# Will this change to a Trainium2 kernel pass its check?

The kernel runs 3 model parts in a row (starcoder3, gmlpb, pe) on the 8 cores of one Trainium2 chip. It is written with Tile and Bass and kept as a source tree under src/, which a build step joins into one file. The check builds it, runs it in the instruction-level simulator with the race detector on, and compares the outputs with a reference. The source before the change passes.

## The change

~~~diff
--- a/src/gmlp/order.py
+++ b/src/gmlp/order.py
@@ -19,7 +19,7 @@
         if b == 0:
             plan.load_win1(s, (2,), s.m["sv"])
         else:
-            eplan.load(s, ("w_q",), s.m["sv"])
+            eplan.load(s, ("w_o",), s.m["sv"])
         fill(s, 4 if b else 3)
         gate.mix(s, b, big)
         if b == 0:
@@ -31,11 +31,11 @@
         if b == 0:
             down.send_rows(s, 0)
             s.sp.wait(win0_over, (s.pe, s.pe.n))
-            eplan.load(s, ("w_k",), None)
+            eplan.load(s, ("w_k", "w_q"), None)
         x = out
     eplan.load(s, ("w_v",), s.m["gate"])
     gate.send(s, ready[0])
-    eplan.load(s, ("w_o", "w_up", "w_down"), s.m["all1", 0])
-    eplan.load_scales(s)
+    eplan.load(s, ("w_up",), s.m["all1", 0])
+    eplan.load_scale(s, s.els, "ls_a", None)
     s.m["block1_over"] = [(s.pe, s.pe.n), (s.dve, s.dve.n), (s.act, s.act.n)]
 
--- a/src/pe/mlp.py
+++ b/src/pe/mlp.py
@@ -44,7 +44,7 @@
     dve, marks = s.dve, []
     bias = (s.c["ones"][96:97, :48], s.rows_c[96:97, :], s.m["ebd"])
     b, ps, mark = fold_halves(s, s.egot[:48], 48, 512, [s.m["egot", 0], s.m["egot", 1]], ring, bias)
-    dve.wait(mark, s.m["elm"], s.m["ex2s"], *s.m["down_over"])
+    dve.wait(mark, s.m["els_m"], s.m["ex2s"], *s.m["down_over"])
     halves = [slice(512 * j, 512 * j + 512) for j in range(2)]
     for j, js in enumerate(halves):
         marks.append(dve.mark(dve.e.tensor_tensor(s.y2[:, js], ps[64 * j : 64 * j + 48, :], s.elm[:, js], ALU.mult)))
--- a/src/pe/order.py
+++ b/src/pe/order.py
@@ -12,7 +12,6 @@
     enter.normalise(s, [B(i) for i in (1, 2, 3, 4)])
     down.pull(s)
     down.send(s, 3)
-    down.send(s, 4)
     big, small = B(1, 2), B(3, 4)
     sr, tr, mr = B(6, 7), B(3, 4), B(5)
     k, q = qkv.block(s, "w_k", big), qkv.block(s, "w_q", big)
@@ -37,12 +36,15 @@
     s.m["down_over"] = [(s.pe, s.pe.n)]
     down.own_pulled(s)
     down.send_rows(s, 1)
+    down.send(s, 4, after=s.m["emixall"])
+    plan.load(s, ("w_down",), s.m["emixall"])
+    plan.load_scale(s, s.elm, "ls_m", None)
     down.own(s, 3, 0, 80, B(0), s.act)
-    down.own(s, 4, 0, 80, B(0), s.act)
     for t in range(3):
         out.tile(s, t, B(1, 2))
     out.send_stats(s)
     out.send_x2(s, B(3))
+    down.own(s, 4, 0, 80, B(0), s.act)
     down.send_rows(s, 2)
     down.send(s, 5, after=s.m["eh2"])
     out.weight_sums(s, B(4))
--- a/src/pe/out.py
+++ b/src/pe/out.py
@@ -13,7 +13,7 @@
         last = pe.e.matmul(o, lhsT=s.emixall[:, k, t * 128 : (t + 1) * 128], rhs=s.ew["w_o"][:, k], start=False, stop=k == 7)
     done = pe.mark(last)
     slot, d = s.ehn.take(dve)
-    dve.wait(done, s.m["els"], s.m["exown"])
+    dve.wait(done, s.m["els_a"], s.m["exown"])
     m = dve.mark(dve.e.tensor_tensor(d, o, s.els, ALU.mult))
     ring.give(b, m)
     dve.wait(m)
--- a/src/pe/plan.py
+++ b/src/pe/plan.py
@@ -47,9 +47,8 @@
     s.sp.wait(after)
     for n in names:
         s.m["e", n] = s.stream.slices(s.ew[n], rows(s.ins[N + n]), 8)
-def load_scales(s):
-    s.m["els"] = s.stream.load(s.els, s.ins[N + "ls_a"].partition_broadcast(128))
-    s.m["elm"] = s.stream.load(s.elm, s.ins[N + "ls_m"].partition_broadcast(48), s.m["mixall_read"])
+def load_scale(s, out, name, after):
+    s.m["e" + name] = s.stream.load(out, s.ins[N + name].partition_broadcast(out.shape[0]), [after])
 def store_y1(s):
     s.m["out1"] = s.stream.load(s.out1[:, :].rearrange("(i p) f -> p i f", p=128), s.all1, [s.m["all1", 0], s.m["all1", 3]])
 
--- a/src/star/order.py
+++ b/src/star/order.py
@@ -18,24 +18,21 @@
     first.stats(s, 0)
     first.sums_on_act(s, 2)
     first.normalise(s, 0)
+    first.stats(s, 1)
     first.turn(s, 0)
     first.load_rest(s)
-    first.stats(s, 1)
     first.normalise(s, 1)
     first.stats_from_sums(s, 2)
     first.normalise(s, 2)
     first.turn(s, 1)
     first.turn(s, 2)
     qkv.own_weights(s)
-    for raw, o in zip(s.raw_tables, (s.cos, s.sin)):
-        s.m["tables"] = rope.table(s, raw, s.m["tables_raw"], 5, 64, True, s.wide, s.turn_ring, o)
-    first.stats(s, 3)
-    vectors.turn(s, s.turn_ring)
-    qkv.scale_bias(s)
     first.gain(s, 0)
     accs = [B(j).take(s.pe) for j in range(4)]
     for k in range(24):
         qkv.chunk(s, 0, k, accs)
+        if k == 0:
+            first.stats(s, 3)
         if k == 4:
             first.normalise(s, 3)
             first.turn(s, 3)
@@ -43,6 +40,11 @@
         if k == 12:
             first.normalise(s, 4)
             first.turn(s, 4)
+            vectors.turn(s, s.turn_ring)
+            qkv.scale_bias(s)
+        if k == 16:
+            for raw, o in zip(s.raw_tables, (s.cos, s.sin)):
+                s.m["tables"] = rope.table(s, raw, s.m["tables_raw"], 5, 64, True, s.wide, s.turn_ring, o)
     out.load(s, s.pid["sp"])
     up.load(s, 0, 12, [s.m["tables"], s.m["wkv_own"], (s.dve, s.m["xn", 4][1])])
     s.m["rows_gone"] = [(s.dve, s.dve.n), (s.pe, s.pe.n)]
~~~

## Review

The diff replaces load_scales in src/pe/plan.py with load_scale and drops the wait on s.m["mixall_read"] for the tile s.elm. This look, taken from that hunk, asks where els, elm and the ew weights are placed in memory.

~~~text
$ cat -n src/pe/plan.py | sed -n '1,60p'
1	from src.common import softmax
2	from src.common.clock import Ring
3	from src.common.kit import F32, rows
4	from src.common.plan import region
5	from src.pe.config import N, T, D, TILES
6	def place(s):
7	    f, a, c, b = region(s, "F"), region(s, "A"), region(s, "C", 6144), region(s, "B")
8	    s.ew = {n: f.take("e" + n, [128, k, m]) for n, k, m in (("w_k", 8, 128), ("w_q", 8, 128), ("w_v", 8, 128), ("w_o", 8, 128), ("w_up", 8, 512), ("w_down", 4, D))}
9	    s.all1 = c.take("all1", [128, 4, 512])
10	    s.emixall = c.take("emixall", [128, 8, T])
11	    s.els = c.take("els", [128, 128])
12	    s.ehT, s.eh2, s.ex2s = a.take("ehT", [128, 8, T]), a.take("eh2", [128, 8, T]), a.take("ex2s", [48, 8, 128])
13	    s.eq, s.ek, s.evT = (a.take(n, [128, T]) for n in ("eq", "ek", "evT"))
14	    s.ev = a.take("ev", [128, TILES, 128])
15	    s.exn = Ring([a.take(f"exn{i}", [128, 512]) for i in range(3)])
16	    s.epT = Ring([a.take(f"epT{i}", [128, TILES, T]) for i in range(2)])
17	    s.e_soft = softmax.rings(a, "esm", T)
18	    s.emix, s.ehown = a.take("emix", [128, T]), a.take("ehown", [128, T])
19	    s.ex2, s.exown = a.take("ex2", [128, TILES, 128]), a.take("exown", [128, TILES, 128])
20	    s.ehid = a.take("ehid", [128, 4, T])
21	    s.ehn = Ring([a.take(f"ehn{i}", [128, 128]) for i in range(2)])
22	    s.ejunk = region(s, "F", 24 * 1024 + 1792).take("ejunk", [128, 128])
23	    s.epart, s.egot, s.y2 = b.take("epart", [128, TILES, D]), b.take("egot", [128, 8, D]), b.take("y2", [48, D])
24	    s.elm = region(s, "E", 28672).take("elm", [48, D])
25	    s.ebo = region(s, "F", 24 * 1024 + 1536).take("ebo", [1, 128])
26	    s.all2 = s.nc.dram_tensor("all2", [T, D], s.y2.dtype)
27	    s.out1 = s.nc.dram_tensor("out1", [512, 512], s.y2.dtype)
28	    g = region(s, "G", 2304, 4864)
29	    s.ecos, s.esin = g.take("ecos", [128, T]), g.take("esin", [128, T])
30	    s.eraw = [g.take(f"eraw{i}", [128, TILES, 32]) for i in range(2)]
31	    q = region(s, "G", s.xown_byte, s.xown_byte + 4096)
32	    r = region(s, "G", s.xown_byte + 8192, s.q_byte)
33	    s.ewide = Ring([r.take("ewide0", [128, TILES, 128])])
34	    s.e_rope = [Ring([x.take(f"erope_{n}{i}", [128, T]) for i in range(2)]) for n, x in zip("sab", (q, q, r))]
35	    s.est, s.egot_st, s.etot = q.take("est", [128, TILES, 2], F32), q.take("egot_st", [128, 8, TILES, 2], F32), q.take("etot", [128, TILES, 2], F32)
36	    s.etmp = Ring([region(s, "A", 3072 * i).take(f"etmp{i}", [128, 2, T], F32) for i in range(2)])
37	    s.espread = region(s, "A", 17408).take("espread", [128, 2, T], F32)
38	    s.egb, s.egw, s.evals = q.take("egb", [128, 8, 2]), q.take("egw", [128, 4, 2], F32), q.take("evals", [128, TILES, 2], F32)
39	    s.ehilo, s.erows = q.take("ehilo", [128, TILES, 2, 2]), region(s, "A", 14336).take("erows", [2, 2, T])
40	    s.esmall, s.eln = q.take("esmall", [128, 4, TILES], F32), q.take("eln", [128, TILES, 8], F32)
41	def load_early(s, after):
42	    st, ins = s.stream, s.ins
43	    s.m["etab"] = [st.load(r, ins[N + n].rearrange("(p t) w -> p t w", p=128), after) for n, r in zip(("cos", "sin"), s.eraw)]
44	    s.m["ebo"] = st.load(s.ebo, ins[N + "b_o"].unsqueeze(0))
45	    s.m["ebd"] = st.load(s.rows_c[96:97, :], ins[N + "b_down"].unsqueeze(0))
46	def load(s, names, after):
47	    s.sp.wait(after)
48	    for n in names:
49	        s.m["e", n] = s.stream.slices(s.ew[n], rows(s.ins[N + n]), 8)
50	def load_scales(s):
51	    s.m["els"] = s.stream.load(s.els, s.ins[N + "ls_a"].partition_broadcast(128))
52	    s.m["elm"] = s.stream.load(s.elm, s.ins[N + "ls_m"].partition_broadcast(48), s.m["mixall_read"])
53	def store_y1(s):
54	    s.m["out1"] = s.stream.load(s.out1[:, :].rearrange("(i p) f -> p i f", p=128), s.all1, [s.m["all1", 0], s.m["all1", 3]])
~~~

Lines 6 to 24 show ew taken in order w_k, w_q, w_v, w_o, w_up, w_down from region F, els after all1 and emixall in region C from 6144, and elm in region E at 28672. The other owners of those bytes are not shown yet. This look, from the hunks in src/pe/order.py, asks in which order that block sends and owns down steps 3 and 4, and uses PSUM banks.

~~~text
$ cat -n src/pe/order.py | sed -n '1,70p'
1	from src.common import consts
2	from src.pe import attend, enter, mlp, out, plan, qkv
3	from src.star import down
4	from src.star.order import fill
5	def run(s):
6	    B = s.banks.ring
7	    consts.build_late(s)
8	    qkv.tables(s, B(1, 2))
9	    fill(s, 3)
10	    enter.own_columns(s, s.pid["pool"])
11	    plan.store_y1(s)
12	    enter.normalise(s, [B(i) for i in (1, 2, 3, 4)])
13	    down.pull(s)
14	    down.send(s, 3)
15	    down.send(s, 4)
16	    big, small = B(1, 2), B(3, 4)
17	    sr, tr, mr = B(6, 7), B(3, 4), B(5)
18	    k, q = qkv.block(s, "w_k", big), qkv.block(s, "w_q", big)
19	    qkv.evacuate(s, "w_k", k, big, small)
20	    v = qkv.block(s, "w_v", big)
21	    qkv.evacuate(s, "w_q", q, big, small)
22	    qkv.evacuate(s, "w_v", v, big, small)
23	    for u in range(9):
24	        if u < 6:
25	            attend.scores(s, u, sr)
26	            attend.soften(s, u, sr)
27	        if u == 1:
28	            qkv.turn_v(s, small)
29	        if u in (5, 8):
30	            attend.product(s, (u - 5) // 3, mr)
31	        if 2 <= u < 8:
32	            attend.turn(s, u - 2, tr)
33	        if u in (1, 2):
34	            fill(s, 1)
35	    attend.send(s)
36	    fill(s, 99)
37	    s.m["down_over"] = [(s.pe, s.pe.n)]
38	    down.own_pulled(s)
39	    down.send_rows(s, 1)
40	    down.own(s, 3, 0, 80, B(0), s.act)
41	    down.own(s, 4, 0, 80, B(0), s.act)
42	    for t in range(3):
43	        out.tile(s, t, B(1, 2))
44	    out.send_stats(s)
45	    out.send_x2(s, B(3))
46	    down.send_rows(s, 2)
47	    down.send(s, 5, after=s.m["eh2"])
48	    out.weight_sums(s, B(4))
49	    mlp.up(s, B(1, 2, 3, 4), lambda: out.statistics(s, [B(6), B(7)]))
50	    out.send_residual(s)
51	    mlp.down(s, B(4, 5, 6, 7))
52	    down.own(s, 5, 0, 80, B(0), s.act)
53	    down.send_rows(s, 3)
54	    mlp.own(s, B(1, 2))
~~~

Both hunks in src/pe/plan.py and src/pe/order.py move loads into tiles whose earlier owners are not shown by the placement lines read so far. This look asks which tiles are placed in regions E, F and C across the whole source, and where the marks els, elm, mixall_read and emixall are set or waited for.

~~~text
$ grep -rnE 'region\(s, "[EFC]"|def region|"elm"|"els"|"els_|"mixall_read"|"emixall"|load_scales|"wdown|down_over' src
src/pe/mlp.py:37:            clock.wait(done, *s.m["down_over"])
src/pe/mlp.py:47:    dve.wait(mark, s.m["elm"], s.m["ex2s"], *s.m["down_over"])
src/pe/order.py:37:    s.m["down_over"] = [(s.pe, s.pe.n)]
src/pe/plan.py:7:    f, a, c, b = region(s, "F"), region(s, "A"), region(s, "C", 6144), region(s, "B")
src/pe/plan.py:10:    s.emixall = c.take("emixall", [128, 8, T])
src/pe/plan.py:11:    s.els = c.take("els", [128, 128])
src/pe/plan.py:22:    s.ejunk = region(s, "F", 24 * 1024 + 1792).take("ejunk", [128, 128])
src/pe/plan.py:24:    s.elm = region(s, "E", 28672).take("elm", [48, D])
src/pe/plan.py:25:    s.ebo = region(s, "F", 24 * 1024 + 1536).take("ebo", [1, 128])
src/pe/plan.py:50:def load_scales(s):
src/pe/plan.py:51:    s.m["els"] = s.stream.load(s.els, s.ins[N + "ls_a"].partition_broadcast(128))
src/pe/plan.py:52:    s.m["elm"] = s.stream.load(s.elm, s.ins[N + "ls_m"].partition_broadcast(48), s.m["mixall_read"])
src/pe/attend.py:34:    s.m["emixall"] = s.exchange.gather("emix", s.emixall, s.emix, "R p t -> S p R t", [s.m["emix", h] for h in (0, 1)])
src/pe/out.py:11:    pe.wait(s.m["emixall"])
src/pe/out.py:16:    dve.wait(done, s.m["els"], s.m["exown"])
src/common/plan.py:12:def region(s, span, first=0, last=None):
src/gmlp/order.py:39:    eplan.load_scales(s)
src/gmlp/plan.py:5:    f, c, a = region(s, "F"), region(s, "C", 6144), region(s, "A")
src/star/down.py:9:    e = region(s, "E")
src/star/down.py:11:    s.bd80 = region(s, "E").take("bd80", [80, D])
src/star/down.py:12:    s.part = [region(s, "E", 10240).take("part0", [128, TILES, 512]), one, e.take("part2", [128, TILES, 1536])]
src/star/down.py:13:    s.red = region(s, "E", 25600).take("red", [80, 1024])
src/star/down.py:16:    s.y0 = region(s, "C").take("y0", [80, D])
src/star/down.py:39:    over = (s.m["mixall_read"], s.m.get("x2b"), s.m["part_sent", 0] if g == 2 else None)
src/star/first.py:7:    f, b, d = region(s, "F"), region(s, "B"), region(s, "D")
src/star/order.py:105:    s.m["mixall_read"] = [(s.pe, s.pe.n)]
src/star/order.py:118:    down.load(s, [s.m["h2", 4], *s.m["mixall_read"], *(s.m["acc", 1, j] for j in range(3)), s.m["vT", 1], s.m["kv_read", 1]])
src/star/attend.py:7:    f = region(s, "F")
src/star/attend.py:11:    e = region(s, "E")
src/star/out.py:6:    c, g = region(s, "C"), s.g
src/star/out.py:11:    tail = region(s, "F", 24 * 1024)
~~~

The search showed elm at E 28672 beside src/star/down.py tiles part0, bd80, part2 and red in region E, and mixall_read set at src/star/order.py:105. The block's order puts send 3, send 4 before attend. This look follows down.send and region E into src/star/down.py and asks which bytes its tiles hold and who waits.

~~~text
$ cat -n src/star/down.py | sed -n '1,80p'
1	from src.common.fold import fold
2	from src.common.kit import ALU, rows
3	from src.common.plan import region
4	from src.star.config import N, CHUNKS, TILES, D
5	GROUPS = ((0, 1), (1, 2), (3, 3))
6	ROWS = ((0, 1), (1, 2), (3, 2), (5, 1))
7	def place(s):
8	    s.wd = region(s, "B").take("wd", [128, 6, D])
9	    e = region(s, "E")
10	    one = e.take("part1", [128, TILES, 1024])
11	    s.bd80 = region(s, "E").take("bd80", [80, D])
12	    s.part = [region(s, "E", 10240).take("part0", [128, TILES, 512]), one, e.take("part2", [128, TILES, 1536])]
13	    s.red = region(s, "E", 25600).take("red", [80, 1024])
14	    s.got0 = region(s, "G", s.xown_byte).take("got0", [80, 8, 512])
15	    s.got = region(s, "D").take("got", [80, 8, 1536])
16	    s.y0 = region(s, "C").take("y0", [80, D])
17	    s.all0 = [s.nc.dram_tensor(f"all0_{r}", [640, 512 * n], s.y0.dtype) for r, (_, n) in enumerate(ROWS)]
18	def load(s, after):
19	    s.m["bd80"] = s.stream.load(s.bd80, s.ins[N + "b_down"].partition_broadcast(80), after)
20	    s.m["wd"] = s.stream.slices(s.wd, rows(s.ins[N + "w_down"]), 1)
21	def send_residual(s):
22	    s.m["x2s"] = s.exchange.scatter("x2", s.x2s, s.x2, "R (S p) i f -> S (i p) R f", [s.m["x2", t] for t in range(TILES)])
23	    s.m["residual_sent"] = s.exchange.read
24	def add_bias(s):
25	    x = s.x2s.rearrange("p R f -> p (R f)")
26	    s.dve.wait(s.m["x2s"], s.m["bd80"])
27	    s.m["x2b"] = s.dve.mark(s.dve.e.tensor_tensor(x, x, s.bd80, ALU.add))
28	def partial(s, j, t, ring, clock):
29	    pe = s.pe
30	    g = next(i for i, (f, n) in enumerate(GROUPS) if f <= j < f + n)
31	    at = 512 * (j - GROUPS[g][0])
32	    c = next(i for i, (f, n) in enumerate(CHUNKS) if f <= t < f + n)
33	    b, ps = ring.take(pe)
34	    pe.wait(s.m["hid", c])
35	    for k in range(6):
36	        pe.wait(s.m["wd"][k])
37	        last = pe.e.matmul(ps, lhsT=s.hid[:, k, t * 128 : (t + 1) * 128], rhs=s.wd[:, k, j * 512 : (j + 1) * 512], start=k == 0, stop=k == 5)
38	    done = pe.mark(last)
39	    over = (s.m["mixall_read"], s.m.get("x2b"), s.m["part_sent", 0] if g == 2 else None)
40	    clock.wait(done, *over)
41	    out = s.part[g][:, t, at : at + 512]
42	    mark = clock.mark(clock.e.copy(out, ps) if clock is s.act else clock.e.tensor_copy(out, ps))
43	    ring.give(b, mark)
44	    s.m.setdefault(("partial", g), {})[j, t] = mark
45	def signal(s):
46	    s.m["ready"] = s.exchange.signal("rdy", list(s.m["partial", 1].values()))
47	def pull(s):
48	    s.m["sum"], s.m["part_read"] = s.exchange.pull("dn1", s.red, s.part[1], "R (S p) i f -> S (i p) f", s.m["ready"])
49	def own_pulled(s):
50	    s.dve.wait(s.m["sum"], s.m["x2b"])
51	    x = s.x2s.rearrange("p R f -> p (R f)")
52	    mark = s.dve.mark(s.dve.e.tensor_tensor(s.y0[:, 512:1536], s.red, x[:, 512:1536], ALU.add))
53	    s.m["y0", 1] = s.m["y0", 2] = mark
54	def send(s, j, t0=0, n=TILES, after=None):
55	    g = 2 if j else 0
56	    at = slice(512 * (j - 3), 512 * (j - 2)) if j else slice(0, 512)
57	    got = s.got if j else s.got0
58	    marks = [m for (jj, t), m in s.m["partial", g].items() if jj == j and t0 <= t < t0 + n]
59	    if (j, t0) == (0, 0):
60	        marks.append(s.exchange.signal("free", [s.m["residual_sent"], *s.m["h_read"]]))
61	    mark = s.exchange.scatter(f"dn{j}_{t0}", got[16 * t0 : 16 * (t0 + n), :, at], s.part[g][:, t0 : t0 + n, at], "R (S p) i f -> S (i p) R f", [*marks, after])
62	    s.m.setdefault(("got", j), []).append(mark)
63	    s.m.setdefault(("part_sent", g), []).append(s.exchange.read)
64	def own(s, j, first, last, ring, clock):
65	    js = slice(j * 512, (j + 1) * 512)
66	    got = s.got[:, :, 512 * (j - 3) : 512 * (j - 2)] if j else s.got0
67	    res = (s.c["ident"][:last, :last], s.x2s.rearrange("p R f -> p (R f)")[:last, js], s.m["x2b"])
68	    b, ps, mark = fold(s, got, last, s.m["got", j], ring, [res])
69	    clock.wait(mark)
70	    out, src = s.y0[first:last, js], ps[first:last]
71	    done = clock.mark(clock.e.copy(out, src) if clock is s.act else clock.e.tensor_copy(out, src))
72	    ring.give(b, done)
73	    s.m["folded", j] = mark
74	    s.m["y0", j] = [*s.m.get(("y0", j), []), done]
75	def send_rows(s, r):
76	    f, w = ROWS[r]
77	    out = s.all0[r][:, :].rearrange("(i s p) f -> s i p f", s=8, p=16)
78	    ready = [s.m["y0", j] for j in range(f, f + w)]
79	    s.m["all0", r] = s.exchange.to_root(f"y0_{r}", lambda rank: out[rank], s.y0[:, f * 512 : (f + w) * 512], ready)
~~~

Lines 9 to 13 put part1 first in E, part0 and part2 from 10240 and red from 25600; send at 58 to 63 waits on partial marks and writes got, and appends the read mark to part_sent. This look, from w_o and w_q in the src/gmlp/order.py hunk, asks which gmlp tiles in region F lie under those weights (w_o from 6144, w_q from 2048).

~~~text
$ cat -n src/gmlp/plan.py | sed -n '1,60p'
1	from src.common.kit import BF, F32, rows
2	from src.common.plan import region
3	from src.gmlp.config import N
4	def place(s):
5	    f, c, a = region(s, "F"), region(s, "C", 6144), region(s, "A")
6	    s.win = [f.take("win0", [128, 4, 3072]), a.take("win1", [128, 4, 3072])]
7	    s.wout = [c.take("wout0", [128, 12, 512]), a.take("wout1", [128, 12, 512])]
8	    d = region(s, "D")
9	    s.wpos_raw = d.take("wpos_raw", [128, 4, 512])
10	    old = region(s, "G", s.xown_byte)
11	    s.posT = [old.take(f"posT{b}", [128, 4, 512]) for b in (0, 1)]
12	    s.gX = d.take("gX", [64, 512], F32)
13	    s.gxn, s.ghT = d.take("gxn", [64, 512]), d.take("ghT", [128, 4, 64])
14	    s.uv = d.take("uv", [128, 1536])
15	    s.sv, s.mixed = d.take("sv", [128, 4, 192]), d.take("mixed", [128, 4, 192])
16	    s.gate, s.gpT = d.take("gate", [64, 8, 192]), d.take("gpT", [128, 12, 64])
17	    s.gs = [d.take(f"gs{b}", [128, 192]) for b in (0, 1)]
18	    s.bs = [d.take(f"bs{b}", [128, 192]) for b in (0, 1)]
19	    s.rows_a, s.rows_c = d.take("rows_a", [128, 1024]), region(s, "D", 28672).take("rows_c", [128, 1024])
20	    s.y1 = region(s, "D", 27648).take("y1", [64, 512])
21	    s.gsm, s.gtmp = d.take("gsm", [128, 48], F32), d.take("gtmp", [64, 512], F32)
22	    s.bin_rows, s.bout_rows = [s.rows_a, s.rows_c], [s.rows_a[96:97, :512], s.rows_a[96:97, 512:]]
23	def load_first(s, after):
24	    st, ins = s.stream, s.ins
25	    s.m["win", 0] = st.slices(s.win[0], rows(ins[N + "w_in0"]), 1, after)
26	    s.m["wout", 0] = st.slices(s.wout[0], rows(ins[N + "w_out0"]), 6)
27	def _rows(s, out, b):
28	    return [s.stream.load(out[32 * i : 32 * i + 1, :], b[i * 1024 : (i + 1) * 1024].unsqueeze(0)) for i in range(3)]
29	def load_second(s, up_over, quiet):
30	    st, ins = s.stream, s.ins
31	    s.sp.wait(*up_over)
32	    s.m["bin", 0] = _rows(s, s.rows_a, ins[N + "b_in0"])
33	    s.sp.wait(*quiet)
34	    s.m["wpos", 0] = st.load(s.wpos_raw, rows(ins[N + "w_pos0"]))
35	    s.m["bout"] = [st.load(s.bout_rows[b], ins[N + f"b_out{b}"].unsqueeze(0)) for b in (0, 1)]
36	    s.m["gsbs"] = []
37	    for b in (0, 1):
38	        s.m["gsbs"] += [st.load(s.gs[b], ins[N + f"g_s{b}"].partition_broadcast(128)), st.load(s.bs[b], ins[N + f"b_s{b}"].partition_broadcast(128))]
39	    load_win1(s, (0, 1), None)
40	def load_win1(s, ks, after):
41	    s.sp.wait(after)
42	    w = rows(s.ins[N + "w_in1"])
43	    for k in ks:
44	        s.m.setdefault(("win", 1), []).append(s.stream.load(s.win[1][:, k : k + 1], w[:, k : k + 1]))
45	def load_rest1(s):
46	    s.m["bin", 1] = _rows(s, s.rows_c, s.ins[N + "b_in1"])
47	    s.m["wpos", 1] = s.stream.load(s.wpos_raw, rows(s.ins[N + "w_pos1"]), s.m["pos_turned", 0])
48	    s.m["wout", 1] = s.stream.slices(s.wout[1], rows(s.ins[N + "w_out1"]), 6)
~~~

Lines 6 and 7 put win0 at the start of F, under all ew weights, and wout0 in C from 6144, under els; line 41 makes load_win1 wait for the mark passed as after (sv for k 2) on the sp engine. This look, from the src/star/order.py hunk, asks what surrounds the moved rope.table, vectors.turn, scale_bias and first.stats calls.

~~~text
$ cat -n src/star/order.py | sed -n '1,79p'
1	from src.common import consts, rope, vectors
2	from src.common.clock import Count
3	from src.common.kit import ACT
4	from src.gmlp import plan as gplan
5	from src.pe import plan as eplan
6	from src.star import attend, down, first, norm2, out, qkv, up
7	from src.star.config import N
8	def front(s):
9	    B = s.banks.ring
10	    s.m["eps"] = s.dve.mark(s.dve.e.memset(s.eps, 1e-5))
11	    first.load_first(s)
12	    _small_loads(s)
13	    s.act.wait(s.m["eps"])
14	    s.act.e.activation(s.ln_small[:, 0, 43:44], s.eps, ACT.Sqrt)
15	    vectors.load(s)
16	    consts.build(s)
17	    s.turn_ring = B(5, 6, 7)
18	    first.stats(s, 0)
19	    first.sums_on_act(s, 2)
20	    first.normalise(s, 0)
21	    first.turn(s, 0)
22	    first.load_rest(s)
23	    first.stats(s, 1)
24	    first.normalise(s, 1)
25	    first.stats_from_sums(s, 2)
26	    first.normalise(s, 2)
27	    first.turn(s, 1)
28	    first.turn(s, 2)
29	    qkv.own_weights(s)
30	    for raw, o in zip(s.raw_tables, (s.cos, s.sin)):
31	        s.m["tables"] = rope.table(s, raw, s.m["tables_raw"], 5, 64, True, s.wide, s.turn_ring, o)
32	    first.stats(s, 3)
33	    vectors.turn(s, s.turn_ring)
34	    qkv.scale_bias(s)
35	    first.gain(s, 0)
36	    accs = [B(j).take(s.pe) for j in range(4)]
37	    for k in range(24):
38	        qkv.chunk(s, 0, k, accs)
39	        if k == 4:
40	            first.normalise(s, 3)
41	            first.turn(s, 3)
42	            first.stats(s, 4)
43	        if k == 12:
44	            first.normalise(s, 4)
45	            first.turn(s, 4)
46	    out.load(s, s.pid["sp"])
47	    up.load(s, 0, 12, [s.m["tables"], s.m["wkv_own"], (s.dve, s.m["xn", 4][1])])
48	    s.m["rows_gone"] = [(s.dve, s.dve.n), (s.pe, s.pe.n)]
49	    first.gain(s, 1, 4)
50	    qkv.send_kv(s, 0, *accs[3], B(3))
51	    for j in range(3):
52	        qkv.evacuate(s, 0, j, *accs[j], B(j))
53	        qkv.rotate(s, 0, j, s.turn_ring)
54	    accs = B(0, 1)
55	    s.score_ring, s.flip_ring, s.mix_ring = B(2, 3, 4), B(5, 6), B(7)
56	    qkv.send_kv(s, 1, *next(qkv.block(s, 1, None, accs)), accs)
57	    for part in qkv.block(s, 1, 0, accs):
58	        pass
59	    up.load(s, 12, 24, [s.m["kv_all", 0], s.m["kv_all", 1]])
60	    qkv.evacuate(s, 1, 0, *part, accs)
61	    qkv.rotate(s, 1, 0, s.flip_ring)
62	    qkv.receive_kv(s, 0)
63	    qkv.rotate(s, 0, None, s.flip_ring)
64	    qkv.turn_v(s, (0, 1, 2), s.flip_ring)
65	    units = _units(s)
66	    for j in (1, 2):
67	        for part in qkv.block(s, 1, j, accs):
68	            next(units)
69	        qkv.evacuate(s, 1, j, *part, accs)
70	        qkv.rotate(s, 1, j, s.flip_ring)
71	    qkv.receive_kv(s, 1)
72	    qkv.rotate(s, 1, None, s.flip_ring)
73	    qkv.turn_v(s, (3, 4), s.flip_ring)
74	    s.attention = units
75	def _small_loads(s):
76	    raw = Count(s.tc, "tables_raw")
77	    for t, n in ((s.ga, "g_a"), (s.ba, "b_a")):
78	        raw.add(s.act.e.dma_start(out=t, in_=s.ins[N + n].rearrange("(p k) -> p k", p=128)), 16)
79	    for t, n in zip(s.raw_tables, ("cos", "sin")):
~~~

Lines 30 to 49 show the two rope tables, vectors.turn and scale_bias ahead of the chunk loop, and up.load waiting for tables on 47; memory users there are not shown. From region and the exchange and stream calls in src/pe/plan.py and src/star/down.py, this look asks which other spans regions take, where exchange and stream are defined, and who waits for tables or part_sent.

~~~text
$ grep -rnE 'region\(s, "[A-Z]{2,}|region\(s, "[GD]"|def (scatter|gather|pull|slices|scale_bias|turn|table|wait|stats|chunk)\(|"part_sent"|"folded"|"tables"|class ' src
src/pe/plan.py:28:    g = region(s, "G", 2304, 4864)
src/pe/plan.py:31:    q = region(s, "G", s.xown_byte, s.xown_byte + 4096)
src/pe/plan.py:32:    r = region(s, "G", s.xown_byte + 8192, s.q_byte)
src/pe/attend.py:13:def turn(s, u, ring):
src/schedule.py:31:    g = s.g = region(s, "G")
src/common/clock.py:1:class Count:
src/common/clock.py:10:class Clock(Count):
src/common/clock.py:14:    def wait(self, *marks):
src/common/clock.py:27:class Ring:
src/common/arena.py:4:class Arena:
src/common/arena.py:21:class Region:
src/common/banks.py:2:class Banks:
src/common/banks.py:8:class BankRing:
src/common/stream.py:3:class Stream:
src/common/stream.py:15:    def slices(self, out, in_, step, after=()):
src/common/state.py:6:class State:
src/common/rope.py:3:def table(s, raw, loaded, tiles, width, twice, wide, ring, out):
src/common/vectors.py:22:def turn(s, ring):
src/common/exchange.py:7:class Exchange:
src/common/exchange.py:32:    def pull(self, name, out, in_, pattern, ready, **sizes):
src/common/exchange.py:40:    def gather(self, name, out, in_, pattern, after=(), **sizes):
src/common/exchange.py:42:    def scatter(self, name, out, in_, pattern, after=(), **sizes):
src/common/softmax.py:4:class Rings:
src/common/softmax.py:28:def turn(s, pi, p, ready, nb, out, ring, clock, r):
src/build.py:43:class Module:
src/build.py:112:            self.edit(n.lineno, line.index(n.name.encode(), line.index(b"class " if isinstance(n, ast.ClassDef) else b"def ", n.col_offset) + 4), n.name, self.prefix + n.name)
src/gmlp/pos.py:2:def turn(s, b, ring, clock):
src/gmlp/pos.py:12:        clock.wait(done, s.m["residual_sent"], s.m["h_read"], s.m["folded", 0])
src/gmlp/plan.py:8:    d = region(s, "D")
src/gmlp/plan.py:10:    old = region(s, "G", s.xown_byte)
src/gmlp/plan.py:19:    s.rows_a, s.rows_c = d.take("rows_a", [128, 1024]), region(s, "D", 28672).take("rows_c", [128, 1024])
src/gmlp/plan.py:20:    s.y1 = region(s, "D", 27648).take("y1", [64, 512])
src/gmlp/enter.py:13:def turn(s, b, ring):
src/star/down.py:14:    s.got0 = region(s, "G", s.xown_byte).take("got0", [80, 8, 512])
src/star/down.py:15:    s.got = region(s, "D").take("got", [80, 8, 1536])
src/star/down.py:39:    over = (s.m["mixall_read"], s.m.get("x2b"), s.m["part_sent", 0] if g == 2 else None)
src/star/down.py:47:def pull(s):
src/star/down.py:63:    s.m.setdefault(("part_sent", g), []).append(s.exchange.read)
src/star/down.py:73:    s.m["folded", j] = mark
src/star/first.py:7:    f, b, d = region(s, "F"), region(s, "B"), region(s, "D")
(54 lines in all)
~~~

No region call in the literal form takes a span of two letters; the truncated list did not show every wait for tables or where scale_bias is. Exchange and Stream are in src/common/exchange.py and stream.py. From the moved qkv.scale_bias and the qkv.chunk calls, this look asks what qkv.py places where and whether chunk needs scale_bias or the tables.

~~~text
$ cat -n src/star/qkv.py | sed -n '1,80p'
1	from src.common import rope
2	from src.common.banks import half
3	from src.common.clock import Ring
4	from src.common.kit import F32, ALU, ACT
5	from src.common.plan import region
6	from src.common.vectors import col
7	from src.star.config import N, SCALE, T, PASSES
8	def place(s):
9	    g = s.g
10	    s.q, s.k, s.vT, s.v = (g.take(n, sh) for n, sh in (("q", [128, 3, T]), ("k", [128, T]), ("vT", [128, T]), ("v", [128, 5, 128])))
11	    at = g.at_ - g.first
12	    s.rope_s = Ring([g.take(f"rope_s{i}", [128, 384]) for i in range(4)])
13	    s.rope_a, s.rope_b = (Ring([g.take(f"rope_{n}{i}", [128, 384]) for i in range(2)]) for n in "ab")
14	    s.x2s = region(s, "G", at).take("x2s", [80, 8, 384])
15	    c = region(s, "B", 18432)
16	    s.wkv_own = c.take("wkv_own", [128, 24, 64])
17	    s.kv_own = [c.take(f"kv_own{p}", [128, n // 2]) for p, (_, n) in enumerate(PASSES)]
18	    s.kv_all = [c.take(f"kv_all{p}", [128, 2, 2, n // 2]) for p, (_, n) in enumerate(PASSES)]
19	def own_weights(s):
20	    s.dve.wait(*s.m["wkv"])
21	    for i, w in enumerate((s.wk, s.wv)):
22	        s.m["wkv_own"] = s.dve.mark(s.dve.e.tensor_copy(s.wkv_own[:, :, 32 * i : 32 * i + 32], w))
23	def _kv(s, p, k, ps):
24	    n = PASSES[p][1] // 2
25	    w = s.wkv_own[:, k]
26	    for h in range(2):
27	        last = s.pe.e.matmul(ps[64 * h : 64 * h + 64, :n], lhsT=w, rhs=s.hT[p][:, k, h * n : (h + 1) * n], start=k == 0, stop=k == 23)
28	    return last
29	def chunk(s, p, k, accs):
30	    pe = s.pe
31	    pe.wait(s.m["h", p][k], s.m["wkv_own"], s.m["wq"][k])
32	    n = PASSES[p][1]
33	    last = _kv(s, p, k, accs[3][1])
34	    if k == 23:
35	        s.m["kv", p] = pe.mark(last)
36	    for j in range(3):
37	        last = pe.e.matmul(accs[j][1][:, :n], lhsT=s.wq[:, k, j * 128 : (j + 1) * 128], rhs=s.hT[p][:, k], start=k == 0, stop=k == 23)
38	        if k == 23:
39	            s.m["acc", p, j] = pe.mark(last)
40	def block(s, p, j, ring):
41	    pe = s.pe
42	    n = PASSES[p][1]
43	    i, ps = ring.take(pe)
44	    for k in range(24):
45	        pe.wait(s.m["h", p][k])
46	        if j is None:
47	            last = _kv(s, p, k, ps)
48	        else:
49	            last = pe.e.matmul(ps[:, :n], lhsT=s.wq[:, k, j * 128 : (j + 1) * 128], rhs=s.hT[p][:, k], start=k == 0, stop=k == 23)
50	        if j is not None and k % 8 == 7 and k < 23:
51	            yield
52	    s.m[("kv", p) if j is None else ("acc", p, j)] = pe.mark(last)
53	    yield i, ps
54	def send_kv(s, p, i, ps, ring):
55	    n = PASSES[p][1] // 2
56	    s.dve.wait(s.m["kv", p])
57	    mark = s.dve.mark(s.dve.e.tensor_copy(s.kv_own[p], ps[:, :n]))
58	    ring.give(i, mark)
59	    def parts_of(rank):
60	        to = slice(32 * (rank % 4), 32 * (rank % 4) + 32)
61	        return [(s.kv_all[p][to, v, h], s.kv_own[p][64 * h + 32 * v : 64 * h + 32 * v + 32, :]) for v in range(2) for h in range(2)]
62	    s.m["kv_all", p] = s.exchange.to_group(f"kv{p}", parts_of, [mark])
63	    s.m["kv_read", p] = s.exchange.read
64	def receive_kv(s, p):
65	    act, (t0, n) = s.act, PASSES[p]
66	    act.wait(s.m["kv_all", p], s.m["vec"])
67	    whole = s.kv_all[p].rearrange("p v h t -> p v (h t)")
68	    slot, k = s.rope_s.take(act)
69	    mark = act.mark(act.e.activation(k[:, :n], whole[:, 0], ACT.Identity, bias=col(s, N + "b_k"), scale=1.0))
70	    s.m["raw_qk", p, None] = (slot, k, mark)
71	    s.m["vT", p] = act.mark(act.e.activation(s.vT[:, t0 : t0 + n], whole[:, 1], ACT.Identity, bias=col(s, N + "b_v"), scale=1.0))
72	def evacuate(s, p, j, i, ps, ring):
73	    n, act = PASSES[p][1], s.act
74	    act.wait(s.m["acc", p, j], s.m["vec"])
75	    slot, q = s.rope_s.take(act)
76	    mark = act.mark(act.e.activation(q[:, :n], ps[:, :n], ACT.Identity, bias=s.bq_scaled[:, j : j + 1], scale=SCALE))
77	    ring.give(i, mark)
78	    s.m["raw_qk", p, j] = (slot, q, mark)
79	def rotate(s, p, j, ring):
80	    slot, q, mark = s.m["raw_qk", p, j]
~~~

Line 31 has chunk wait for h, wkv_own and wq, while evacuate at 74 waits for vec; neither needs the rope tables, and lines 15 to 18 put wkv_own in B from 18432. Where scale_bias stands these lines did not show. From the moved first.stats calls and region F, B and D in first.py, this look asks what these tiles share and what stats, normalise and turn wait for.

~~~text
$ cat -n src/star/first.py | sed -n '1,78p'
1	from src.common.banks import half
2	from src.common.clock import Ring
3	from src.common.kit import BF, F32, ALU, ACT
4	from src.common.plan import region
5	from src.star.config import N, TILES, D
6	def place(s):
7	    f, b, d = region(s, "F"), region(s, "B"), region(s, "D")
8	    s.x = Ring([f.take(f"xin{i}", [128, D]) for i in range(4)])
9	    s.wq = b.take("wq", [128, 24, 384])
10	    s.wk, s.wv = s.early.take("wk", [128, 24, 32]), s.early.take("wv", [128, 24, 32])
11	    s.hT = (d.take("hTa", [128, 24, 384]), d.take("hTb", [128, 24, 256]))
12	    s.ln_junk = region(s, "D", 18432).take("ln_junk", [128, D])
13	    s.ln_small = s.early.take("ln_small", [128, TILES, 44], F32)
14	def load_first(s):
15	    s.m["x"], s.m["wq"] = {}, []
16	    for t in range(3):
17	        _load_x(s, t)
18	    by_partition = lambda n: s.ins[N + n].rearrange("(p k) n -> p k n", p=128)
19	    s.m["wkv"] = [s.stream.load(t, by_partition(n)) for t, n in ((s.wk, "w_k"), (s.wv, "w_v"))]
20	    _load_wq(s, 0)
21	def load_rest(s):
22	    _load_x(s, 3)
23	    _load_wq(s, 1)
24	    _load_x(s, 4)
25	    _load_wq(s, 2)
26	    _load_wq(s, 3)
27	def _load_wq(s, g):
28	    k = slice(6 * g, 6 * g + 6)
29	    s.m["wq"] += [s.stream.load(s.wq[:, k], s.ins[N + "w_q"].rearrange("(p k) n -> p k n", p=128)[:, k])] * 6
30	def _load_x(s, t):
31	    i, slot, free = s.x.open()
32	    s.m["x"][t] = (i, slot, s.stream.load(slot, s.ins[N + "x"][t * 128 : (t + 1) * 128, :], free))
33	def stats(s, t):
34	    dve, act, (_, x, loaded), sm = s.dve, s.act, s.m["x"][t], s.ln_small[:, t]
35	    dve.wait(loaded)
36	    for k in range(6):
37	        last = dve.e.bn_stats(sm[:, 6 * k : 6 * k + 6], x[:, k * 512 : (k + 1) * 512])
38	    dve.wait(dve.mark(last))
39	    mv = dve.mark(dve.e.bn_aggr(sm[:, 36:38], sm[:, 0:36].rearrange("p (a b) -> p a b", b=6)))
40	    act.wait(mv, s.m["eps"])
41	    s.m["ln_sd", t] = act.mark(act.e.activation(sm[:, 38:39], sm[:, 37:38], ACT.Sqrt, bias=s.eps, scale=1.0))
42	def sums_on_act(s, t):
43	    act, (_, x, loaded), sm = s.act, s.m["x"][t], s.ln_small[:, t]
44	    act.wait(loaded)
45	    act.wait(act.mark(act.e.activation(s.ln_junk, x, ACT.Copy, accum_out=sm[:, 40:41])))
46	    s.m["ln_sums"] = act.mark(act.e.activation(s.ln_junk, x, ACT.Square, accum_out=sm[:, 41:42]))
47	def stats_from_sums(s, t):
48	    dve, act, sm = s.dve, s.act, s.ln_small[:, t]
49	    dve.wait(s.m["ln_sums"])
50	    dve.wait(dve.mark(dve.e.tensor_scalar(sm[:, 36:38], sm[:, 40:42], 1.0 / D, None, ALU.mult)))
51	    minus_var = dve.mark(dve.e.scalar_tensor_tensor(sm[:, 42:43], sm[:, 36:37], sm[:, 36:37], sm[:, 37:38], ALU.mult, ALU.subtract))
52	    act.wait(minus_var)
53	    s.m["ln_sd", t] = act.mark(act.e.activation(sm[:, 38:39], sm[:, 42:43], ACT.Sqrt, bias=s.eps, scale=-1.0))
54	def normalise(s, t):
55	    dve, (i, x, _), sm = s.dve, s.m["x"][t], s.ln_small[:, t]
56	    dve.wait(s.m["ln_sd", t])
57	    dve.wait(dve.mark(dve.e.reciprocal(sm[:, 39:40], sm[:, 38:39])))
58	    for piece in range(3):
59	        c = x[:, piece * 1024 : (piece + 1) * 1024]
60	        s.m["xn", t] = dve.mark(dve.e.tensor_scalar(c, c, sm[:, 36:37], sm[:, 39:40], ALU.subtract, ALU.mult))
61	def turn(s, t):
62	    i, x, _ = s.m["x"][t]
63	    for piece in range(3):
64	        last = _turn(s, t, piece, x.rearrange("p (q k) -> p k q", k=24), s.m["xn", t])
65	    s.x.give(i, last)
66	def _turn(s, t, piece, x, ready):
67	    b, ps = s.turn_ring.take(s.pe)
68	    s.pe.wait(ready, s.m["ident"])
69	    for k in range(8):
70	        last = s.pe.e.transpose(half(ps)[:, k * 128 : (k + 1) * 128], x[:, piece * 8 + k], s.c["ident"])
71	    done = s.pe.mark(last)
72	    p, c = (0, t) if t < 3 else (1, t - 3)
73	    out = s.hT[p][:, piece * 8 : piece * 8 + 8, c * 128 : (c + 1) * 128]
74	    clock = s.dve if piece == 2 and t in (1, 2) else s.act
75	    clock.wait(done, s.m["ln_sums"])
76	    src = half(ps).rearrange("p (k t) -> p k t", k=8)
77	    copied = clock.mark(clock.e.copy(out, src) if clock is s.act else clock.e.tensor_copy(out, src))
78	    s.turn_ring.give(b, copied)
~~~

Lines 8 to 13 put the four xin slots in F, hTb and ln_junk sharing D from 18432, and wk, wv and ln_small in s.early; load_rest still follows turn 0, whose give on 65 frees a slot. From rope.table's s.wide and s.raw_tables in the diff, this look asks where they, s.early and the vector tiles lie.

~~~text
$ grep -rnE 's\.early|s\.wide|raw_tables|s\.cos\b|bq_scaled|\["vec|\["tables|vec_raw|region\(s, [^"]|def load\(|\b[ef]\.take|tail\.take|turn_ring =' src
src/pe/plan.py:8:    s.ew = {n: f.take("e" + n, [128, k, m]) for n, k, m in (("w_k", 8, 128), ("w_q", 8, 128), ("w_v", 8, 128), ("w_o", 8, 128), ("w_up", 8, 512), ("w_down", 4, D))}
src/pe/plan.py:46:def load(s, names, after):
src/schedule.py:34:    s.cos, s.sin = g.take("cos", [128, 640]), g.take("sin", [128, 640])
src/schedule.py:35:    s.eps, s.bq_scaled = g.take("eps", [128, 1], F32), g.take("bq_scaled", [128, 3], F32)
src/schedule.py:37:    early = s.early = region(s, "A")
src/schedule.py:38:    s.wide = Ring([early.take(f"wide{i}", [128, 5, 128]) for i in range(2)])
src/schedule.py:39:    s.raw_tables = [early.take(n + "_raw", [128, 5, 64]) for n in ("cos", "sin")]
src/common/stream.py:8:    def load(self, out, in_, after=()):
src/common/plan.py:12:def region(s, span, first=0, last=None):
src/common/vectors.py:12:def load(s):
src/common/vectors.py:21:    s.m["vec_rows"] = mark
src/common/vectors.py:25:    s.pe.wait(s.m["vec_rows"], s.m["ident"])
src/common/vectors.py:31:    s.m["vec"] = mark
src/common/softmax.py:16:    ei, e = r.e.take(act)
src/build.py:158:def load(name):
src/gmlp/plan.py:6:    s.win = [f.take("win0", [128, 4, 3072]), a.take("win1", [128, 4, 3072])]
src/star/down.py:10:    one = e.take("part1", [128, TILES, 1024])
src/star/down.py:12:    s.part = [region(s, "E", 10240).take("part0", [128, TILES, 512]), one, e.take("part2", [128, TILES, 1536])]
src/star/down.py:18:def load(s, after):
src/star/first.py:8:    s.x = Ring([f.take(f"xin{i}", [128, D]) for i in range(4)])
src/star/first.py:10:    s.wk, s.wv = s.early.take("wk", [128, 24, 32]), s.early.take("wv", [128, 24, 32])
src/star/first.py:13:    s.ln_small = s.early.take("ln_small", [128, TILES, 44], F32)
src/star/first.py:85:        e.wait(s.m["tables_raw"], *(s.m["raw", p, k // 8, c] for c in range((3, 2)[p])))
src/star/order.py:17:    s.turn_ring = B(5, 6, 7)
src/star/order.py:30:    for raw, o in zip(s.raw_tables, (s.cos, s.sin)):
src/star/order.py:31:        s.m["tables"] = rope.table(s, raw, s.m["tables_raw"], 5, 64, True, s.wide, s.turn_ring, o)
src/star/order.py:47:    up.load(s, 0, 12, [s.m["tables"], s.m["wkv_own"], (s.dve, s.m["xn", 4][1])])
src/star/order.py:79:    for t, n in zip(s.raw_tables, ("cos", "sin")):
src/star/order.py:80:        s.m["tables_raw"] = raw.add(s.act.e.dma_start(out=t, in_=s.ins[N + n].rearrange("(p t) w -> p t w", p=128)), 16)
src/star/up.py:9:def load(s, first, last, after):
src/star/attend.py:9:    s.pT = Ring([f.take(f"pT{i}", [128, 4, 3, 128]) for i in range(2)])
src/star/attend.py:10:    s.mix = [f.take(f"mix{t}", [128, 3, 128]) for t in range(TILES)]
src/star/attend.py:12:    s.mixall = [e.take(f"mixall{t}", [128, 8, 3, 128]) for t in range(TILES)]
src/star/qkv.py:66:    act.wait(s.m["kv_all", p], s.m["vec"])
src/star/qkv.py:74:    act.wait(s.m["acc", p, j], s.m["vec"])
src/star/qkv.py:76:    mark = act.mark(act.e.activation(q[:, :n], ps[:, :n], ACT.Identity, bias=s.bq_scaled[:, j : j + 1], scale=SCALE))
src/star/qkv.py:83:    turned = rope.apply(s, s.c["rot_half"], s.m["rot_half"], q[:, :n], mark, s.cos[:, t0 : t0 + n], s.sin[:, t0 : t0 + n], s.m["tables"], out, ring, [s.rope_a, s.rope_b])
src/star/qkv.py:87:    s.dve.wait(s.m["vec"])
src/star/qkv.py:88:    s.m["vec"] = s.dve.mark(s.dve.e.tensor_scalar(s.bq_scaled, s.vec_cols[:, s.vec_at[N + "b_q"] :][:, :3], SCALE, None, ALU.mult))
src/star/out.py:12:    s.bo = tail.take("bo", [1, 384])
(42 lines in all)
~~~

Lines 37 to 39 of src/schedule.py put wide and raw_tables at the start of A; src/star/attend.py:12 fills E with mixall tiles, under elm; vec is marked by DVE at qkv.py:88. Where the vector rows lie those lines did not show. From down.send's exchange.scatter, this look asks which queue src/common/exchange.py uses, how counts are shared and what a wait for emixall at send 4 blocks.

~~~text
$ cat -n src/common/exchange.py | sed -n '1,75p'
1	from concourse.replica_groups import CoreAddress, get_dma_mask_from_physical, logical_to_physical_core_id
2	from src.common.clock import Count
3	from src.common.kit import ALU
4	ALL = [list(range(8))]
5	LANES = 6
6	ROOT_TOTAL = 96
7	class Exchange:
8	    def __init__(self, tc, pool):
9	        self.tc, self.pool, self.n = tc, pool, 0
10	        self.lanes = [Count(tc, f"sent{i}") for i in range(LANES)]
11	        self.last, self.reads = [None] * LANES, []
12	    def _lane(self):
13	        i = self.n % LANES
14	        self.n += 1
15	        self.pool.wait(self.last[i])
16	        return i, self.lanes[i]
17	    def _send(self, name, out, in_, after, sizes, **form):
18	        arrived = Count(self.tc, "x_" + name)
19	        barrier = {} if self.n else dict(bir_kernel_barrier=ALL)
20	        i, lane = self._lane()
21	        self.pool.wait(*after)
22	        self.pool.e.remote_dma_broadcast_einops(out, in_, arrived.sem, lane.sem, sizes=sizes or None, **form, **barrier)
23	        self.last[i] = self.read = lane.expect(self.pool.e.remote_dma_broadcast_local_sem_inc)
24	        return arrived.expect(16)
25	    def signal(self, name, after=()):
26	        arrived = Count(self.tc, "x_" + name)
27	        i, lane = self._lane()
28	        self.pool.wait(*after)
29	        ins = self.pool.e.remote_sem_update_broadcast(arrived.sem, lane.sem).ins
30	        self.last[i] = lane.expect(ins.local_sem_inc())
31	        return arrived.expect(ins.remote_sem_inc())
32	    def pull(self, name, out, in_, pattern, ready, **sizes):
33	        read = Count(self.tc, "x_" + name)
34	        i, lane = self._lane()
35	        self.pool.wait(ready)
36	        ins = self.pool.e.remote_dma_broadcast_einops(out, in_, read.sem, lane.sem, reduce=pattern, op=ALU.add, sizes=sizes or None).ins
37	        self.last[i] = lane.expect(self.pool.e.remote_dma_broadcast_local_sem_inc)
38	        self.reads.append(read.expect(ins.remote_sem_inc()))
39	        return self.last[i], self.reads[-1]
40	    def gather(self, name, out, in_, pattern, after=(), **sizes):
41	        return self._send(name, out, in_, after, sizes, repeat=pattern)
42	    def scatter(self, name, out, in_, pattern, after=(), **sizes):
43	        return self._send(name, out, in_, after, sizes, rearrange=pattern)
44	    def to_root(self, name, out_of, in_, after=()):
45	        return self._direct(name, lambda rank: [(0, out_of(rank), in_)], 16, ROOT_TOTAL, after)
46	    def to_group(self, name, parts_of, after=()):
47	        near = lambda rank: [(4 * (rank // 4) + r, out, in_) for out, in_ in parts_of(rank) for r in range(4)]
48	        n = 16 * len(near(0))
49	        return self._direct(name, near, n, n, after)
50	    def _direct(self, name, sends_of, most, total, after):
51	        arrived = Count(self.tc, "x_" + name)
52	        i, lane = self._lane()
53	        self.pool.wait(*after)
54	        local, arrivals = {}, [0] * 8
55	        for arm in self.pool.e.switch_core_id():
56	            rank, base = arm.logical % 8, arm.logical - arm.logical % 8
57	            engines = 0
58	            for to, out, in_ in sends_of(rank):
59	                phys = logical_to_physical_core_id(base + to, arm.node_id_4)
60	                peer, mask = CoreAddress.from_physical(phys), get_dma_mask_from_physical(arm.pa.phys, phys)
61	                self.pool.e.remote_dma(out, in_, arrived.sem, lane.sem, peer.pnc, peer.rid, mask)
62	                engines += mask.bit_count()
63	                if rank not in local:
64	                    arrivals[to] += mask.bit_count()
65	            local[rank] = engines
66	            if engines < most:
67	                self.pool.e.nop().then_inc(lane.sem, most - engines)
68	            if total == ROOT_TOTAL and rank:
69	                self.pool.e.nop().then_inc(arrived.sem, total)
70	        assert all(a == total or not a for a in arrivals), arrivals
71	        self.last[i] = self.read = lane.expect(most)
72	        return arrived.expect(total)
~~~

Each exchange name has its own Count of arrivals, lanes wait for their last use at line 15, and scatter waits on pool at 21, so send 4 waits there for emixall after its own gather was issued. Still open: where the vector rows lie, who waits for rows_gone, and how stream reuses its counts. This look asks these for vectors.turn and the tables at their later places.

~~~text
$ grep -rnE 'rows_gone|s\.vec_|vec_rows|[^a-z]c\.take|early\.take|wide\.(take|give)|self\.(lanes|last|n)\b|region\(s, "[AB]"|(stream|st)\.slices' src
src/pe/plan.py:7:    f, a, c, b = region(s, "F"), region(s, "A"), region(s, "C", 6144), region(s, "B")
src/pe/plan.py:9:    s.all1 = c.take("all1", [128, 4, 512])
src/pe/plan.py:10:    s.emixall = c.take("emixall", [128, 8, T])
src/pe/plan.py:11:    s.els = c.take("els", [128, 128])
src/pe/plan.py:36:    s.etmp = Ring([region(s, "A", 3072 * i).take(f"etmp{i}", [128, 2, T], F32) for i in range(2)])
src/pe/plan.py:37:    s.espread = region(s, "A", 17408).take("espread", [128, 2, T], F32)
src/pe/plan.py:39:    s.ehilo, s.erows = q.take("ehilo", [128, TILES, 2, 2]), region(s, "A", 14336).take("erows", [2, 2, T])
src/pe/plan.py:49:        s.m["e", n] = s.stream.slices(s.ew[n], rows(s.ins[N + n]), 8)
src/pe/out.py:29:    pe, c = s.pe, s.vec_at[N + "g_m"]
src/pe/out.py:36:    gain = s.vec_cols[:, c : c + 8][:, s.ds(s.pid["dve"], 1)]
src/pe/out.py:41:    pe, dve, g = s.pe, s.dve, s.vec_at[N + "g_m"]
src/pe/out.py:42:    both = s.vec_cols[:, g : g + 16].rearrange("p (v k) -> p k v", v=2)
src/pe/out.py:53:    u = s.vec_at[N + "b_up"]
src/pe/out.py:54:    s.m["egw"] = dve.mark(dve.e.tensor_tensor(s.egw[:, :, 1], s.egw[:, :, 1], s.vec_cols[:, u : u + 4], ALU.add))
src/schedule.py:37:    early = s.early = region(s, "A")
src/schedule.py:38:    s.wide = Ring([early.take(f"wide{i}", [128, 5, 128]) for i in range(2)])
src/schedule.py:39:    s.raw_tables = [early.take(n + "_raw", [128, 5, 64]) for n in ("cos", "sin")]
src/common/clock.py:3:        self.name, self.sem, self.n = name, tc.alloc_semaphore(name), 0
src/common/clock.py:8:        self.n += by
src/common/clock.py:9:        return (self, self.n)
src/common/clock.py:29:        self.slots, self.credit, self.n = slots, [[] for _ in slots], 0
src/common/clock.py:35:        i = self.n % len(self.slots)
src/common/clock.py:36:        self.n += 1
src/common/arena.py:23:        self.arena, self.first, self.last, self.at_ = arena, first, last, first
src/common/arena.py:30:        assert self.at_ <= self.last, (name, self.at_, self.last)
src/common/banks.py:10:        self.banks, self.ids, self.n = banks, ids, 0
src/common/banks.py:12:        i = self.ids[self.n % len(self.ids)]
src/common/banks.py:13:        self.n += 1
src/common/stream.py:5:        self.sp, self.n = sp, 0
src/common/stream.py:6:        self.lanes = [Count(tc, f"lane{i}") for i in range(RING)]
src/common/stream.py:7:        self.last = [None] * RING
src/common/stream.py:9:        lane = self.n % RING
src/common/stream.py:10:        self.sp.wait(self.last[lane], *after)
src/common/stream.py:11:        mark = self.lanes[lane].add(self.sp.e.dma_start(out=out, in_=in_), 16)
src/common/stream.py:12:        self.last[lane] = mark
src/common/stream.py:13:        self.n += 1
src/common/rope.py:5:    i, w = wide.take(dve)
src/common/rope.py:19:    wide.give(i, done)
src/common/vectors.py:10:    s.vec_rows = region.take("vec_rows", [128, 128])
src/common/vectors.py:11:    s.vec_cols = region.take("vec_cols", [128, 128], F32)
(87 lines in all)
~~~

Those lines answered in part: stream.load waits for its lane's last use and shares RING lanes, and vec_rows and vec_cols are taken from a passed region, whose bytes were not shown; the cut list did not show who waits for rows_gone. That point stays open, likely harmless. The question for the check is whether the moved loads, send 4 and front-end steps keep all orders.

## Verdict

1. The change moves weight and scale loads, delays send 4 and own 4, and moves rope tables and vectors.turn into the chunk loop.
2. F: win0 (src/gmlp/plan.py:6) lies under all ew. w_q now follows the sp wait for the PE count after block 0; w_o and w_down come later on sp. This point is closed.
3. els in C lies under wout0 (plan.py:7); its load still follows the wait for all1 on sp, as before.
4. Heaviest risk: elm at E 28672 lies in mixall4 (src/star/attend.py:12). plan.load now waits for emixall on sp before elm. That gather waits for emix, likely produced by PE work later than mixall_read; red and part2 end below 28672 (src/star/down.py:9-13). This point is likely closed.
5. Send 4 blocks pool for emixall, whose gather was issued earlier in attend.send; own arrival counts and lane waits (src/common/exchange.py:12-24) form no cycle. Own 4 still precedes send_rows 2, which needs y0 4.
6. Chunk waits for h, wkv_own and wq (src/star/qkv.py:31), evacuate for vec, rotate and up.load for tables: marks are set before use. Stats 1 and 3 precede their normalise. turn_ring uses banks 5 to 7, accs 0 to 3.
7. Stream lanes wait for their last use (src/common/stream.py:10). Renamed marks els_a and els_m match their readers.
8. Open: the bytes of vec_rows against out.load, and rows_gone; likely harmless.

Forecast: passes.

## The check

~~~text
tile_stack_starcoder3_gmlpb_pe.py: 39 modules, 1728 lines
Relative error of output 0 in the simulator: 5.263e-03
Relative error of output 1 in the simulator: 7.730e-03
Relative error of output 2 in the simulator: 8.410e-03
1 passed
~~~

## What the pass rests on

The changed kernel passed with relative errors up to 8.410e-03. With the tables moved to k == 16, the mark xn 4 in the diff now comes before them, so up.load's wait for tables may carry new weight. From that wait, this look asks which bytes up.load writes and whether they lie on wide and raw_tables at the start of A.

~~~text
$ cat -n src/star/up.py | sed -n '1,30p'
1	from src.common.kit import ACT, rows
2	from src.common.plan import region
3	from src.common.vectors import col
4	from src.star.config import N, CHUNKS, T
5	def place(s):
6	    s.wu = region(s, "A").take("wu", [128, 24, 768])
7	    q = region(s, "G", s.q_byte)
8	    s.hid = q.take("hid", [128, 6, T])
9	def load(s, first, last, after):
10	    s.m["wu"] = [*s.m.get("wu", []), *s.stream.slices(s.wu[:, first:last], rows(s.ins[N + "w_up"])[:, first:last], 4, after)]
11	def block(s, c, m, ring):
12	    f, n = CHUNKS[c]
13	    t0, w = f * 128, n * 128
14	    pe, act = s.pe, s.act
15	    b, ps = ring.take(pe)
16	    pe.wait(*(s.m["h2", t] for t in range(f, f + n)))
17	    for k in range(24):
18	        pe.wait(s.m["wu"][k])
19	        last = pe.e.matmul(ps[:, :w], lhsT=s.wu[:, k, m * 128 : (m + 1) * 128], rhs=s.h2[:, f : f + n, k // 3, k % 3], start=k == 0, stop=k == 23)
20	    done = pe.mark(last)
21	    act.wait(done)
22	    s.m["hid", c] = act.mark(act.e.activation(s.hid[:, m, t0 : t0 + w], ps[:, :w], ACT.Gelu_apprx_tanh, bias=col(s, N + "b_up", m), scale=1.0))
23	    ring.give(b, s.m["hid", c])
~~~

Yes: wu starts region A, so the first slice of up.load, k 0 to 3, writes over wide0, wide1 and both raw tables. From the call rope.table in the diff, this look asks which engines read raw and wide and which mark becomes s.m["tables"].

~~~text
$ cat -n src/common/rope.py | sed -n '1,36p'
1	from src.common.banks import half
2	from src.common.kit import ALU
3	def table(s, raw, loaded, tiles, width, twice, wide, ring, out):
4	    dve, pe = s.dve, s.pe
5	    i, w = wide.take(dve)
6	    dve.wait(loaded)
7	    if twice:
8	        parts = [w[:, :, h * width : (h + 1) * width] for h in range(2)]
9	    else:
10	        v = w.rearrange("p t (h c two) -> p t h c two", h=2, two=2)
11	        parts = [v[:, :, h, :, e] for h in range(2) for e in range(2)]
12	    for part in parts:
13	        mark = dve.mark(dve.e.tensor_copy(part, raw))
14	    b, ps = ring.take(pe)
15	    pe.wait(mark, s.m["ident"])
16	    for t in range(tiles):
17	        last = pe.e.transpose(half(ps)[:, t * 128 : (t + 1) * 128], w[:, t], s.c["ident"])
18	    done = pe.mark(last)
19	    wide.give(i, done)
20	    dve.wait(done)
21	    mark = dve.mark(dve.e.tensor_copy(out.rearrange("f (p t) -> f t p", t=tiles), half(ps)[:, : tiles * 128].rearrange("f (t p) -> f t p", t=tiles)))
22	    ring.give(b, mark)
23	    return mark
24	def apply(s, rot, rot_ready, q, ready, cos, sin, tables, out, ring, temps):
25	    dve, pe, n = s.dve, s.pe, q.shape[1]
26	    b, ps = ring.take(pe)
27	    pe.wait(ready, rot_ready)
28	    turned = pe.mark(pe.e.matmul(ps[:, :n], lhsT=rot, rhs=q, start=True, stop=True))
29	    i, a = temps[0].take(dve)
30	    dve.wait(ready, tables)
31	    m1 = dve.mark(dve.e.tensor_tensor(a[:, :n], q, cos, ALU.mult))
32	    j, c = temps[1].take(dve)
33	    dve.wait(turned)
34	    m2 = dve.mark(dve.e.tensor_tensor(c[:, :n], ps[:, :n], sin, ALU.mult))
35	    ring.give(b, m2)
36	    dve.wait(m1, m2)
~~~

DVE copies raw into wide at line 13, PE transposes wide at 17, and the returned mark is the DVE copy at 21 that waited for PE. From out.load at src/star/order.py:46, which the diff shows just before up.load on sp, this look asks whether it makes sp wait for anything later than xn 4, which would shield A without the tables mark.

~~~text
$ cat -n src/star/out.py | sed -n '1,32p'
1	from concourse import bass
2	from src.common.kit import ALU, ACT, rows
3	from src.common.plan import region
4	from src.star.config import N, TILES
5	def place(s):
6	    c, g = region(s, "C"), s.g
7	    s.wo = c.take("wo", [128, 24, 384])
8	    s.xown_byte = g.at_ - g.first
9	    s.xown = g.take("xown", [128, TILES, 384])
10	    s.x2 = g.take("x2", [128, TILES, 384])
11	    tail = region(s, "F", 24 * 1024)
12	    s.bo = tail.take("bo", [1, 384])
13	    s.junk = tail.take("junk", [128, 384])
14	def load(s, pid):
15	    st, x = s.stream, s.ins[N + "x"].rearrange("(t p) n -> p t n", p=128)
16	    s.m["xown"] = st.load(s.xown, x[:, :, bass.ds(pid * 384, 384)])
17	    s.m["bo"] = st.load(s.bo, s.ins[N + "b_o"].unsqueeze(0))
18	    s.m["wo"] = st.slices(s.wo, rows(s.ins[N + "w_o"]), 12)
19	def tile(s, t, ring):
20	    pe, dve, act = s.pe, s.dve, s.act
21	    b, ps = ring.take(pe)
22	    pe.wait(s.m["bo"], s.m["ones"])
23	    pe.e.matmul(ps[:, :384], lhsT=s.c["ones"][:1, :], rhs=s.bo, start=True, stop=False)
24	    pe.wait(s.m["mixall", t])
25	    for k in range(24):
26	        pe.wait(s.m["wo"][k])
27	        last = pe.e.matmul(ps[:, :384], lhsT=s.mixall[t][:, k // 3, k % 3], rhs=s.wo[:, k], start=False, stop=k == 23)
28	        if k % 8 == 7 and k < 23:
29	            yield
30	    done = pe.mark(last)
31	    st = s.norm_st[:, t]
32	    dve.wait(done, s.m["xown"])
~~~

No: out.load passes no wait of its own to the stream, so beyond lane reuse those lines show nothing that makes sp wait for the tables. The mark xn 4 is now made at k == 12, before rope.table at k == 16. This patch asks whether the tables mark in up.load is what keeps the wu slice off wide and raw_tables.

The wait for s.m["tables"] in up.load keeps the DMA of wu, which starts region A, off wide0, wide1 and the raw tables, which start region A too. Before the change xn 4 followed the tables on DVE and likely covered them; now xn 4 comes at k == 12 and the tables at k == 16, so this mark alone likely orders them. Without it the sp engine can write wu while DVE reads raw or writes wide and PE transposes wide, and the race detector should object.

~~~diff
--- a/src/star/order.py
+++ b/src/star/order.py
@@ -46,7 +46,7 @@
             for raw, o in zip(s.raw_tables, (s.cos, s.sin)):
                 s.m["tables"] = rope.table(s, raw, s.m["tables_raw"], 5, 64, True, s.wide, s.turn_ring, o)
     out.load(s, s.pid["sp"])
-    up.load(s, 0, 12, [s.m["tables"], s.m["wkv_own"], (s.dve, s.m["xn", 4][1])])
+    up.load(s, 0, 12, [s.m["wkv_own"], (s.dve, s.m["xn", 4][1])])
     s.m["rows_gone"] = [(s.dve, s.dve.n), (s.pe, s.pe.n)]
     first.gain(s, 1, 4)
     qkv.send_kv(s, 0, *accs[3], B(3))
~~~

The build should succeed and the run should end in a data race: the race detector should raise RaceCondition on region A between the wu load from up.load and the accesses of rope.table to wide or the raw tables.

~~~text
tile_stack_starcoder3_gmlpb_pe.py: 39 modules, 1728 lines
E   concourse.bass_interp.WorkerRaceCondition: Worker process crashed during simulation: 1 (exit code 1), 2 (exit code 1), 3 (exit code 1), 4 (exit code 1), 5 (exit code 1), 6 (exit code 1), 7 (exit code 1), 8 (exit code 1)
E   Worker 1 raised bass_rust.RaceCondition: Single-core race (core 0)
E   WRITE(timed_kernel/wu_173) without proper synchronization with prior op READ(timed_kernel/cos_raw_118) which is DVE instruction #59, but this WRITE is only synchronized with DVE instructions through #55. The current op is SDMA packets on HWDGE queue of SP (qSPDynamicHW) engines 0,1,2,3,4,5,6,7,8,9,10,11,12,13,14,15 (#35 on engine 0).
E   Prior Instruction I-766 : DVE TensorCopy out=[dt.bfloat16@timed_kernel/wide0_116_set+64:[[640, 128], [128, 5], [1, 64]]] in=[dt.bfloat16@timed_kernel/cos_raw_118_set:[[320, 128], [1, 320]]]  update:S[dve]++1 layer=timed_kernel
E   Current Instruction I-841 :  SP DMACopy wait:S[dve]>=35 out=[dt.bfloat16@timed_kernel/wu_173_set:[[18432, 128], [768, 4], [1, 768]]] in=[dt.bfloat16@starcoder3_w_up_set:[[768, 128], [98304, 4], [1, 768]]] queue=qSPDynamicHW mode=Copy oob_is_err=True cce_op=AluOpType.bypass single_packet=False ant_dge_precooked=True  update:S[lane5]+=16 layer=timed_kernel
E   Prior READ AP: PhysicalAccessPattern(ap=[[320, 128], [1, 320]], offset=0, dtype=dt.bfloat16, dynamic_ap_info=None, memref='timed_kernel/cos_raw_118', memsetref='timed_kernel/cos_raw_118_set', shape_register=None, bass_ap=None)
E   Current WRITE AP: PhysicalAccessPattern(ap=[[18432, 128], [768, 4], [1, 768]], offset=0, dtype=dt.bfloat16, dynamic_ap_info=None, memref='timed_kernel/wu_173', memsetref='timed_kernel/wu_173_set', shape_register=None, bass_ap=None)
E   Shadow view of prior READ:8
E   Shadow view of current WRITE:467
E   Prior Instruction Traceback:
E     File "test_sim_stack_starcoder3_gmlpb_pe.py", line 1161, in test_tile_stack_starcoder3_gmlpb_pe
E       _rtest()
E     File "test_sim_stack_starcoder3_gmlpb_pe.py", line 867, in test_tile_stack_starcoder3_gmlpb_pe
E       _ret = tile_stack_starcoder3_gmlpb_pe_kernel(tc, ins, outs)
E     File "src/main.py:17, in tile_stack_starcoder3_gmlpb_pe_kernel
E       schedule__run(tc, {k: whole(v) for k, v in ins.items()}, [whole(o) for o in outs])
E     File "src/schedule.py:23, in schedule__run
E       star_order__front(s)
E     File "src/star/order.py:47, in star_order__front
E       s.m["tables"] = common_rope__table(s, raw, s.m["tables_raw"], 5, 64, True, s.wide, s.turn_ring, o)
E     File "src/common/rope.py:13, in common_rope__table
E       mark = dve.mark(dve.e.tensor_copy(part, raw))
E   Current Instruction Traceback:
E     File "test_sim_stack_starcoder3_gmlpb_pe.py", line 1161, in test_tile_stack_starcoder3_gmlpb_pe
E       _rtest()
E     File "test_sim_stack_starcoder3_gmlpb_pe.py", line 867, in test_tile_stack_starcoder3_gmlpb_pe
E       _ret = tile_stack_starcoder3_gmlpb_pe_kernel(tc, ins, outs)
E     File "src/main.py:17, in tile_stack_starcoder3_gmlpb_pe_kernel
E       schedule__run(tc, {k: whole(v) for k, v in ins.items()}, [whole(o) for o in outs])
E     File "src/schedule.py:23, in schedule__run
E       star_order__front(s)
E     File "src/star/order.py:49, in star_order__front
E       star_up__load(s, 0, 12, [s.m["wkv_own"], (s.dve, s.m["xn", 4][1])])
E     File "src/star/up.py:10, in star_up__load
E       s.m["wu"] = [*s.m.get("wu", []), *s.stream.slices(s.wu[:, first:last], common_kit__rows(s.ins[star_config__N + "w_up"])[:, first:last], 4, after)]
E     File "src/common/stream.py:19, in slices
E       marks += [self.load(out[:, k : k + n], in_[:, k : k + n], after)] * n
E     File "src/common/stream.py:11, in load
E       mark = self.lanes[lane].add(self.sp.e.dma_start(out=out, in_=in_), 16)
E   caused by RuntimeError: in instruction I-841: OpDebugInfo(OpDebugInfoData { op_name: None, tensorizer_id: None, filename: Some("tile_stack_starcoder3_gmlpb_pe.py"), lineno: Some(208), bass_funcname: Some("common_stream__Stream.load"), kernel_name: Some("test_tile_stack_starcoder3_gmlpb_pe:timed_kernel"), 
E   (The other workers' errors are in this exception's `raised`, and on stderr.)
1 failed
~~~

## Why

In src/schedule.py, wide and raw_tables start region A, as does wu in src/star/up.py. The change moves rope.table to k == 16, after xn 4 at k == 12, while up.load still passes s.m["tables"] to the sp stream. That mark is the DVE copy which follows PE's transposes of wide. The changed kernel passed; with just this mark removed, the race detector raised RaceCondition: the wu write on the SP queue against DVE's read of cos_raw, which is DVE instruction #59, with synchronization only through #55. The runs do not isolate the elm load after emixall, the delayed send 4 or the moved w_q and w_o loads. In these runs, the wu load held where it waited for the tables mark and failed where rope.table came after xn 4 and that wait was gone.

Read before the verdict: src/pe/plan.py:1-60, src/pe/order.py:1-70, src/star/down.py:1-80, src/gmlp/plan.py:1-60, src/star/order.py:1-79, src/star/qkv.py:1-80, src/star/first.py:1-78, src/common/exchange.py:1-75.
